# Will this change to a Trainium2 kernel pass its check?

The kernel runs 3 model parts in a row (falcon3, mt5d, qwen306) on the 8 cores of one Trainium2 chip. It is written with Tile and Bass and kept as a source tree under src/, which a build step joins into one file. The check builds it, runs it in the instruction-level simulator with the race detector on, and compares the outputs with a reference. The source before the change passes.

## The change

~~~diff
--- a/src/mt5d/cross.py
+++ b/src/mt5d/cross.py
@@ -74,6 +74,7 @@
     product = lambda i, tiles, n: out.product(k, out.side_by_side(k.bank[BANKS[i]], n, PARTS[i][0][0]), w, mix, tiles, 24 * PARTS[i][1], n, first=False)
     k.P.wait(*p.w_in["wo"], *p.w_in["wcq"])
     full = [k.P.up(product(u, PARTS[u][0], 144)) for u in range(3)]
+    p.mix_arrived = full[0]
     h_in, kept, sq = [], [], []
     for u in range(3):
         h_in.append(stream(k, u, full[u]))
--- a/src/qwen306/qkv.py
+++ b/src/qwen306/qkv.py
@@ -5,7 +5,8 @@
 def take_x(k, A):
     p = k.q
     b = k.bank[A]
-    k.V.wait(added(k, b[:, 0:96], lambda s: k.m.next_in[:, s, :]))
+    p.x_arrived = added(k, b[:, 0:96], lambda s: k.m.next_in[:, s, :])
+    k.V.wait(p.x_arrived)
     k.dve.tensor_copy(p.x0[:, 0:6, :], b[:, 0:96].rearrange("p (i n) -> p i n", i=6))
     p.x_in = k.V.up(k.dve.tensor_copy(p.x0[:, 6:8, :], b[:, 0:32].rearrange("p (i n) -> p i n", i=2)))
     p.norm.begin(p.x0[:], "qwen306_g_a", p.x_in, p.h)
--- a/src/schedule.py
+++ b/src/schedule.py
@@ -41,7 +41,7 @@
     for t in range(2):
         with Section(k):
             if t == 0:
-                k.w.hold_sent(p.mix[0])
+                k.w.hold_sent(p.mix[1])
                 load.gate_up(k, 0, "up", 0, 1)
             wo.run(k, t)
         wo.send(k, t)
@@ -52,7 +52,7 @@
     wo.send_squares(k)
     wo.send_residual(k)
     with Section(k):
-        k.w.hold_sent(p.x1g[0])
+        k.w.hold_sent(p.x1g[1])
         k.w.depth = 4
         load.gate_up(k, 0, "up", 1, 2)
         load.gate_up(k, 1)
@@ -65,6 +65,7 @@
         down.first(k)
         down.product(k, (4, 5))
         m_load.self_attention(k, lambda i: load.down(k, 1, 4, ((0,), (1,), (2, 3))[i]))
+        load.down(k, 2, 4)
     down.send(k)
 def mt5d(k):
     p = k.m
@@ -80,20 +81,13 @@
     with Section(k):
         k.w.hold(p.norm.factors(k.bank[5]))
         m_load.cross_attention(k)
+        m_load.head_rows(k, "co")
         down.product(k, (9,))
     qkv.send_factors(k)
     with Section(k):
         down.product(k, (7, 10))
     with Section(k):
         m_attention.run(k)
-        k.w.hold(p.mix_in)
-        m_load.head_rows(k, "co")
-        q_load.keys(k, 0, 4)
-        m_load.paired(k, "gate", "w_gate")
-        m_load.paired(k, "up", "w_up")
-        load.down(k, 2, 4)
-        q_load.keys(k, 4, 8)
-        m_load.plain(k, "down", "w_down")
     m_attention.send(k)
     down.send_rest(k, 0, 160)
     with Section(k):
@@ -107,9 +101,14 @@
         q_qkv.gains(k)
     with Section(k):
         cross.run(k)
-        k.w.hold(*out.parts(k, "wco", (0, 1, 2, 5)))
+        k.w.hold(p.mix_arrived)
+        q_load.keys(k, 0, 4)
+        m_load.paired(k, "gate", "w_gate")
+        m_load.paired(k, "up", "w_up")
+        m_load.plain(k, "down", "w_down")
+        q_load.keys(k, 4, 8)
         q_load.front(k, "q")
-        q_load.front(k, "kv")
+        out.parts(k, "wco", (0, 1, 2, 5))
     out.send(k)
     with Section(k):
         k.turner.run(k, 7, (4, 6, 7))
@@ -121,16 +120,14 @@
     qkv.send(k, p.h)
     with Section(k):
         k.w.hold(p.norm.factors(k.bank[6]))
-        q_load.values(k, 0, 2)
+        q_load.front(k, "kv")
         tables(k, GELU)
         down.product(k, (14, 15))
     qkv.send_factors(k)
     with Section(k):
         k.turner.run(k, 6, (4, 5, 7))
     with Section(k):
-        k.w.hold(m_ffn.run(k))
-        q_load.values(k, 2, 8)
-        q_load.rest(k)
+        m_ffn.run(k)
     m_ffn.send_next(k)
     out.send(k)
 def qwen306(k):
@@ -141,6 +138,9 @@
     down.send_rest(k, 160, 368)
     with Section(k):
         q_qkv.take_x(k, 4)
+        k.w.hold(p.x_arrived)
+        q_load.values(k, 0, 8)
+        q_load.rest(k)
         warm(k, 7, 4)
         q_qkv.run(k, 4, 5, 6, 3)
         warm(k, 7, 5)
~~~

## Review

The diff moves weight loads between sections of schedule.py and swaps several holds. The first question is how the sections of src/schedule.py stand in order around the first hunks, up to the start of mt5d.

~~~text
$ cat -n src/schedule.py | sed -n '1,80p'
1	from src.common.consts import Consts
2	from src.common.exchange import Exchange
3	from src.common.kernel import Kernel
4	from src.common.lines import Section
5	from src.common.norms import Columns
6	from src.common.warm import warm
7	from src.falcon3 import attention, down, ffn, front, load, plan, reduce, wo
8	from src.mt5d import attention as m_attention, config as m_config, cross, ffn as m_ffn, load as m_load, memory, out, plan as m_plan, qkv, reduce as m_reduce
9	from src.qwen306 import attention as q_attention, cache, config as q_config, ffn as q_ffn, load as q_load, plan as q_plan, qkv as q_qkv
10	LN_EXP, SILU, GELU = "natural_log_exp_and_others", "silu_and_others", "gelu_apprx_tanh_and_others"
11	def tables(k, name):
12	    k.act.preload_act_table_set(name)
13	def falcon3(k):
14	    p = k.f
15	    with Section(k):
16	        tables(k, LN_EXP)
17	        k.w.depth = 6
18	        load.x(k)
19	        k.c.make(k)
20	        load.gain(k)
21	        load.turn_rows(k)
22	        k.c.load(k)
23	        k.rank = k.pool.partition_id()
24	        load.own_x(k)
25	        k.c.load_core(k)
26	        load.qkv(k)
27	        k.sp_rank = k.sp.partition_id()
28	        k.head = k.sp_rank % m_config.ACTIVE
29	        load.wo(k)
30	        load.gate_up(k, 0, "gate")
31	        k.c.make_rest(k)
32	        front.run(k)
33	    attention.send(k, 0)
34	    with Section(k):
35	        attention.second(k)
36	    attention.send(k, 1)
37	    with Section(k):
38	        k.c.turn_cols(k, k.bank[6])
39	        front.own_x(k)
40	        warm(k, 4, 11)
41	    for t in range(2):
42	        with Section(k):
43	            if t == 0:
44	                k.w.hold_sent(p.mix[0])
45	                load.gate_up(k, 0, "up", 0, 1)
46	            wo.run(k, t)
47	        wo.send(k, t)
48	    with Section(k):
49	        wo.squares(k)
50	        wo.residual(k)
51	        warm(k, 4, 14)
52	    wo.send_squares(k)
53	    wo.send_residual(k)
54	    with Section(k):
55	        k.w.hold_sent(p.x1g[0])
56	        k.w.depth = 4
57	        load.gate_up(k, 0, "up", 1, 2)
58	        load.gate_up(k, 1)
59	        ffn.start(k)
60	        for group in (2, 3):
61	            load.gate_up(k, group)
62	        load.down(k, 0, 4)
63	        k.w.depth = 6
64	        ffn.finish(k, lambda: tables(k, SILU))
65	        down.first(k)
66	        down.product(k, (4, 5))
67	        m_load.self_attention(k, lambda i: load.down(k, 1, 4, ((0,), (1,), (2, 3))[i]))
68	    down.send(k)
69	def mt5d(k):
70	    p = k.m
71	    with Section(k):
72	        qkv.gained(k, ("wq", "wk", "wv"), "mt5d_g_a")
73	        down.others(k, 6)
74	        down.product(k, (6,))
75	    with Section(k):
76	        tables(k, LN_EXP)
77	        p.norm.square(p.y0[:], reduce.add_up(k, 0, 4))
78	        down.product(k, (8,), by_dve=True)
79	    qkv.send(k, p.y0)
80	    with Section(k):
~~~

Lines 1-80 show the falcon3 order and the start of mt5d: load.down(k, 2, 4) would follow the self-attention loads, before down.send. Following the other hunks of the diff, what does the rest of src/schedule.py run between the old and new places of the loads?

~~~text
$ cat -n src/schedule.py | sed -n '80,159p'
80	    with Section(k):
81	        k.w.hold(p.norm.factors(k.bank[5]))
82	        m_load.cross_attention(k)
83	        down.product(k, (9,))
84	    qkv.send_factors(k)
85	    with Section(k):
86	        down.product(k, (7, 10))
87	    with Section(k):
88	        m_attention.run(k)
89	        k.w.hold(p.mix_in)
90	        m_load.head_rows(k, "co")
91	        q_load.keys(k, 0, 4)
92	        m_load.paired(k, "gate", "w_gate")
93	        m_load.paired(k, "up", "w_up")
94	        load.down(k, 2, 4)
95	        q_load.keys(k, 4, 8)
96	        m_load.plain(k, "down", "w_down")
97	    m_attention.send(k)
98	    down.send_rest(k, 0, 160)
99	    with Section(k):
100	        qkv.gained(k, ("wcq",), "mt5d_g_c")
101	        cross.residual(k)
102	        memory.turn(k, range(5), (3, 4, 5, 6, 3))
103	        memory.keys(k, (4, 5))
104	        memory.take_values(k, 6, 4, 5, memory.values(k, 6, 4, 5), k.V, k.dve.tensor_copy)
105	        reduce.copy(k)
106	        q_attention.zeros(k)
107	        q_qkv.gains(k)
108	    with Section(k):
109	        cross.run(k)
110	        k.w.hold(*out.parts(k, "wco", (0, 1, 2, 5)))
111	        q_load.front(k, "q")
112	        q_load.front(k, "kv")
113	    out.send(k)
114	    with Section(k):
115	        k.turner.run(k, 7, (4, 6, 7))
116	        down.product(k, (11, 12))
117	    with Section(k):
118	        out.take(k, 5, p.x[:])
119	        p.norm.begin(p.x[:], "mt5d_g_m", p.x_in, p.h)
120	        down.product(k, (13,), by_dve=True)
121	    qkv.send(k, p.h)
122	    with Section(k):
123	        k.w.hold(p.norm.factors(k.bank[6]))
124	        q_load.values(k, 0, 2)
125	        tables(k, GELU)
126	        down.product(k, (14, 15))
127	    qkv.send_factors(k)
128	    with Section(k):
129	        k.turner.run(k, 6, (4, 5, 7))
130	    with Section(k):
131	        k.w.hold(m_ffn.run(k))
132	        q_load.values(k, 2, 8)
133	        q_load.rest(k)
134	    m_ffn.send_next(k)
135	    out.send(k)
136	def qwen306(k):
137	    p = k.q
138	    with Section(k):
139	        tables(k, LN_EXP)
140	        k.turner.run(k, 3, (4, 5, 6))
141	    down.send_rest(k, 160, 368)
142	    with Section(k):
143	        q_qkv.take_x(k, 4)
144	        warm(k, 7, 4)
145	        q_qkv.run(k, 4, 5, 6, 3)
146	        warm(k, 7, 5)
147	        q_attention.scores(k, 4, 5, 6)
148	        warm(k, 7, 7)
149	        q_attention.turned(k, 4, 5, 6)
150	        q_attention.mixed(k, 4)
151	        q_ffn.parts(k, p.wo, p.mix, 2, 2, p.part[0], p.mix_in, p.w_in["wo"])
152	    q_ffn.send(k, p.sum1, p.part[0])
153	    with Section(k):
154	        k.w.hold_sent(p.part[0])
155	        q_load.plain(k, "down", "w_down")
156	        m_reduce.run(k, (3, 4))
157	        reduce.rows(k, (5, 6), reduce.add_up(k, 1, 1))
158	    y0_in = reduce.send(k)
159	    y1_in = m_reduce.send(k)
~~~

The diff changes holds, and its moved loads need memory that other tiles may occupy. The question is where hold, hold_sent and depth are defined, and what places a tile in memory.

~~~text
$ grep -rnE 'def hold|def hold_sent|\.depth|def place|\bat=|\.over\(|release|\.free\(|alloc' src
src/schedule.py:17:        k.w.depth = 6
src/schedule.py:56:        k.w.depth = 4
src/schedule.py:63:        k.w.depth = 6
src/qwen306/ffn.py:21:    k.V.wait(columns(k, b, p.up, p.h, 3, 8, 16, plain, at=48), factor)
src/qwen306/qkv.py:23:    full = columns(k, b, p.wk, p.h, 1, 8, 16, plain, at=32)
src/common/products.py:4:def columns(k, bank, w, src, tiles, depth, tokens, how=pairs, at=0):
src/common/arena.py:15:        self.slab = nc.alloc_sbuf_tensor("slab", [128, self.total], mybir.dt.uint8)
src/common/arena.py:17:        self.bank = [nc.alloc_psum_tensor(f"bank{i}", [128, 512], F32) for i in range(8)]
src/common/arena.py:19:    def place(self, name, shape, dtype, at, live):
src/common/arena.py:26:        t = self.nc.alloc_sbuf_tensor_at(name, list(shape), dtype, offset=self.base + at)
src/common/arena.py:29:    def region(self, name, at=0.0, size=None):
src/common/lines.py:3:        self.k, self.sem, self.n, self.base, self.clocks = k, k.tc.alloc_semaphore(name), 0, 0, {}
src/common/stream.py:7:        self.depth, self.marks, self.held = 4, [], []
src/common/stream.py:11:        if len(self.marks) >= self.depth:
src/common/stream.py:12:            self.line.wait(self.marks[-self.depth])
src/common/stream.py:19:    def hold(self, *marks):
src/common/stream.py:21:    def hold_sent(self, tensor):
src/mt5d/memory.py:23:def values(k, bank, lo, hi, at=0):
src/mt5d/qkv.py:14:def product(k, w, b, at=0):
src/build.py:181:    def place(name):
~~~

The rest of schedule.py shows a hold before most moved loads, and the grep points to src/common/stream.py and src/common/arena.py. How do hold, hold_sent and depth bind the loads?

~~~text
$ cat -n src/common/stream.py | sed -n '1,50p'
1	from src.common.lines import Counter
2	DEPTH = 6
3	class Stream:
4	    def __init__(self, k):
5	        self.k, self.line = k, k.S
6	        self.slots = [Counter(k, f"w{i}") for i in range(DEPTH)]
7	        self.depth, self.marks, self.held = 4, [], []
8	    def load(self, tensor, dst, src):
9	        slot = self.slots[len(self.marks) % DEPTH]
10	        self.line.wait((slot, slot.n))
11	        if len(self.marks) >= self.depth:
12	            self.line.wait(self.marks[-self.depth])
13	        mark = slot.up(self.line.eng.dma_start(out=dst, in_=src), 16, self.line)
14	        self.marks.append(mark)
15	        for touched in ((tensor.name, True), *self.held):
16	            self.k.section.touch(mark, *touched)
17	        self.held = []
18	        return mark
19	    def hold(self, *marks):
20	        self.line.wait(*marks)
21	    def hold_sent(self, tensor):
22	        sp = self.line.eng
23	        sp.clobber_nop([sp.lower_ap(tensor[:])])
24	        self.held.append((tensor.name, True))
25	class Batch:
26	    def __init__(self, k, name, line):
27	        self.k, self.count, self.tensors, self.line = k, Counter(k, name), set(), line
28	    def load(self, tensor, dst, src):
29	        self.count.up(self.line.eng.dma_start(out=dst, in_=src), 16, self.line)
30	        self.tensors.add(tensor.name)
31	    def close(self):
32	        mark = (self.count, self.count.n)
33	        for name in self.tensors:
34	            self.k.section.touch(mark, name, True)
35	        return mark
~~~

Every moved load writes a tile whose place in the slab is set through the arena. Which regions do the plans give to the tiles, among them those of qwen306?

~~~text
$ grep -rnE 'place\(|region\(|t\(\"|live' src
src/qwen306/plan.py:6:        B = a.region("B1")
src/qwen306/plan.py:9:        self.kT = a.region("A", 24).take("q_kT", [128, 16, 512], BF16, (M_CO, Q_ATT))
src/qwen306/plan.py:10:        C = a.region("C")
src/qwen306/plan.py:12:        self.sum1 = a.region("X").take("q_sum1", [128, 8, 128], BF16, (M_CO, Q_OUT))
src/qwen306/plan.py:13:        self.sum2 = a.region("B0", 29.5).take("q_sum2", [128, 8, 128], BF16, (M_CO, Q_OUT))
src/qwen306/plan.py:14:        A = a.region("A")
src/qwen306/plan.py:21:        E = a.region("E", 0, 8)
src/qwen306/plan.py:22:        live = (M_CO, Q_OUT)
src/qwen306/plan.py:23:        self.qpad = E.take("q_qpad", [128, 16, 32], BF16, live)
src/qwen306/plan.py:24:        self.qrow = E.take("q_qrow", [128, 4, 32], BF16, live)
src/qwen306/plan.py:25:        self.x = E.take("q_x", [128, 8, 16], F32, live)
src/qwen306/plan.py:26:        self.x0 = E.take("q_x0", [128, 8, 16], BF16, live)
src/qwen306/plan.py:27:        self.h = E.take("q_h", [128, 8, 16], BF16, live)
src/qwen306/plan.py:28:        self.sq = E.take("q_sq", [128, 8, 16], BF16, live)
src/qwen306/plan.py:29:        self.r = E.take("q_r", [128, 16], F32, live)
src/qwen306/plan.py:30:        self.col = E.take("q_col", [16, 1], F32, live)
src/qwen306/plan.py:32:            E.take("q_" + n, [128, 48], F32, live) for n in ("u", "usq", "ur", "t", "gain", "gain_cos"))
src/qwen306/plan.py:33:        self.inv = E.take("q_inv", [128, 32], F32, live)
src/qwen306/plan.py:34:        self.k = E.take("q_k", [128, 16], BF16, live)
src/qwen306/plan.py:35:        self.v = E.take("q_v", [16, 128], BF16, live)
src/qwen306/plan.py:36:        self.s2 = E.take("q_s2", [128, 16], F32, live)
src/qwen306/plan.py:37:        self.small = E.take("q_small", [128, 8], F32, live)
src/qwen306/plan.py:38:        self.p = E.take("q_p", [128, 528], BF16, live)
src/qwen306/plan.py:39:        self.pT = E.take("q_pT", [128, 5, 32], BF16, live)
src/qwen306/plan.py:40:        self.mix = E.take("q_mix", [128, 2, 16], BF16, live)
src/qwen306/plan.py:41:        self.part = [E.take(f"q_part{i}", [128, 128], BF16, live) for i in range(2)]
src/qwen306/plan.py:42:        self.g = E.take("q_g", [128, 2, 48], F32, live)
src/qwen306/plan.py:43:        self.act = E.take("q_act", [128, 48], F32, live)
src/qwen306/plan.py:44:        self.hid = E.take("q_hid", [128, 3, 16], BF16, live)
src/qwen306/plan.py:45:        S = a.region("S", 13, 5)
src/common/arena.py:19:    def place(self, name, shape, dtype, at, live):
src/common/arena.py:23:            apart = at >= hi or end <= lo or live[0] > span[1] or span[0] > live[1]
src/common/arena.py:24:            assert apart, f"{name} {at}..{end} {live} meets {other} {lo}..{hi} {span}"
src/common/arena.py:25:        self.taken.append((name, at, end, live))
src/common/arena.py:29:    def region(self, name, at=0.0, size=None):
src/common/arena.py:38:    def take(self, name, shape, dtype, live):
src/common/arena.py:39:        t = self.arena.place(name, shape, dtype, self.at, live)
src/common/consts.py:18:        region = k.arena.region("K")
src/mt5d/plan.py:7:        A = a.region("A", 24, 15)
src/mt5d/plan.py:10:        A = a.region("A")
(87 lines in all)
~~~

The mt5d plan is imported by schedule.py line 8 as m_plan. Where in the slab does it place co, gate, up and down, and what offsets and lifetimes does it state?

~~~text
$ cat -n src/mt5d/plan.py | sed -n '1,60p'
1	from src.common.arena import BF16, F32
2	from src.common.stages import F_DOWN, F_DOWN2, F_FFN, F_FFN2, F_FRONT, M_CO, M_CROSS, M_FFN, M_MID, M_OUT, M_QKV, M_SELF, Q_ATT, Q_QKV
3	from src.mt5d.config import KEYS
4	class Plan:
5	    def __init__(self, a):
6	        self.w_in = {}
7	        A = a.region("A", 24, 15)
8	        self.mem = A.take("m_mem", [128, 5, 768], BF16, (F_DOWN, M_CROSS))
9	        self.memT = A.take("m_memT", [128, 6, 640], BF16, (F_DOWN, M_CROSS))
10	        A = a.region("A")
11	        self.wo = A.take("m_wo", [128, 6, 768], BF16, (F_FFN, M_CROSS))
12	        self.xs = A.take("m_xs", [128, 6, 192], F32, (M_MID, M_CROSS))
13	        self.xsq = a.region("A", 45.75).take("m_xsq", [128, 6, 192], BF16, (M_MID, M_CROSS))
14	        self.xh = a.region("E", 8).take("m_xh", [128, 6, 192], BF16, (M_MID, M_CROSS))
15	        D = a.region("D")
16	        for n in ("wck", "wcv", "wq", "wk", "wv", "wcq"):
17	            setattr(self, n, D.take("m_" + n, [128, 6, 128], BF16, (F_FRONT, M_CROSS)))
18	        self.wco = D.take("m_wco", [128, 768], BF16, (F_FRONT, M_CO))
19	        self.ck = D.take("m_ck", [128, 640], BF16, (F_FRONT, M_CROSS))
20	        self.cv = D.take("m_cv", [128, 5, 128], BF16, (F_FRONT, M_CROSS))
21	        B = a.region("B0")
22	        self.gate = B.take("m_gate", [128, 6, 256], BF16, (F_FFN2, M_FFN))
23	        self.up = B.take("m_up", [128, 6, 256], BF16, (F_FFN2, M_FFN))
24	        self.down = B.take("m_down", [128, 2, 768], BF16, (F_FFN2, M_FFN))
25	        self.h_all = B.take("m_h_all", [128, 8, 144], BF16, (M_QKV, M_FFN))
26	        self.r_all = B.take("m_r_all", [128, 8, 24], F32, (M_QKV, M_FFN))
27	        self.mix_all = B.take("m_mix_all", [128, 8, 192], BF16, (M_SELF, M_CROSS))
28	        self.part_in = B.take("m_part_in", [128, 8, 144], BF16, (M_SELF, Q_ATT))
29	        self.next_in = B.take("m_next_in", [128, 8, 96], BF16, (M_FFN, Q_QKV))
30	        self.part = B.take("m_part", [128, 8, 6, 24], BF16, (M_SELF, Q_ATT))
31	        self.next = B.take("m_next", [128, 6, 16], BF16, (M_FFN, Q_ATT))
32	        self.hid = B.take("m_hid", [128, 2, 192], BF16, (M_FFN, M_FFN))
33	        self.l_g, self.l_act = B.take("m_l_g", [128, 64], F32, (M_FFN, M_FFN)), B.take("m_l_act", [128, 32], F32, (M_FFN, M_FFN))
34	        self.l_hid = B.take("m_l_hid", [128, 2, 16], BF16, (M_FFN, M_FFN))
35	        self.g = [B.take(f"m_g{i}", [128, 2, 192], F32, (M_FFN, M_FFN)) for i in range(2)]
36	        self.act = [B.take(f"m_act{i}", [128, 192], F32, (M_FFN, M_FFN)) for i in range(2)]
37	        self.y1T = B.take("m_y1T", [128, 6, 24], BF16, (M_OUT, Q_ATT))
38	        self.y1r = B.take("m_y1r", [24, 768], BF16, (M_OUT, Q_ATT))
39	        S = a.region("S", 4, 4)
40	        live = (F_DOWN2, Q_ATT)
41	        self.y0 = S.take("m_y0", [128, 6, 24], BF16, live)
42	        self.x = S.take("m_x", [128, 6, 24], F32, live)
43	        self.h = S.take("m_h", [128, 6, 24], BF16, live)
44	        self.sq = S.take("m_sq", [128, 6, 24], BF16, live)
45	        self.r = S.take("m_r", [128, 24], F32, live)
46	        self.small = S.take("m_small", [128, 16], F32, live)
47	        self.qk = S.take("m_qk", [128, 2, 192], BF16, live)
48	        self.mix = S.take("m_mix", [128, 192], BF16, live)
49	        self.inv = S.take("m_inv", [128, 192], F32, live)
50	        self.memT_in, self.cv_in = [], []
51	        S = a.region("S", 13, 8)
52	        self.vT = S.take("m_vT", [128, 192], BF16, (M_QKV, M_SELF))
53	        self.v = S.take("m_v", [128, 2, 128], BF16, (M_QKV, M_SELF))
54	        self.p = [S.take(f"m_p{g}", [128, n], BF16, (M_SELF, M_SELF)) for g, n in enumerate(KEYS)]
55	        self.pT = [S.take(f"m_pT{g}", [128, -(-n // 128), 128], BF16, (M_SELF, M_SELF)) for g, n in enumerate(KEYS)]
56	        S = a.region("S", 13, 8)
57	        self.cp = [S.take(f"m_cp{g}", [128, 640], BF16, (M_CROSS, M_CROSS)) for g in range(3)]
58	        self.cpT = [S.take(f"m_cpT{g}", [128, 5, 128], BF16, (M_CROSS, M_CROSS)) for g in range(3)]
~~~

The hold is a wait on the stream's own line, hold_sent adds a clobber_nop on a tensor. In the mt5d plan region A opens with m_wo and m_xs, alive to M_CROSS. Which qwen306 tiles lie in the same region, at lines 4-21 of its plan?

~~~text
$ cat -n src/qwen306/plan.py | sed -n '1,50p'
1	from src.common.arena import BF16, F32
2	from src.common.stages import F_FFN2, M_CO, M_FFN, Q_ATT, Q_FFN, Q_OUT, Q_QKV
3	class Plan:
4	    def __init__(self, a):
5	        self.w_in = {}
6	        B = a.region("B1")
7	        self.v_past, self.k_rows = ([B.take(f"q_{n}{h}", [128, 2, 4, 128], BF16, (F_FFN2 + 1, last)) for h in range(8)]
8	                                    for n, last in (("v_past", Q_ATT), ("k_rows", Q_QKV)))
9	        self.kT = a.region("A", 24).take("q_kT", [128, 16, 512], BF16, (M_CO, Q_ATT))
10	        C = a.region("C")
11	        self.gate, self.up = (C.take("q_" + n, [128, 8, 384], BF16, (M_FFN, Q_FFN)) for n in ("gate", "up"))
12	        self.sum1 = a.region("X").take("q_sum1", [128, 8, 128], BF16, (M_CO, Q_OUT))
13	        self.sum2 = a.region("B0", 29.5).take("q_sum2", [128, 8, 128], BF16, (M_CO, Q_OUT))
14	        A = a.region("A")
15	        late = (M_CO, Q_OUT)
16	        self.wq = A.take("q_wq", [128, 8, 256], BF16, late)
17	        self.wk = A.take("q_wk", [128, 8, 128], BF16, late)
18	        self.wv = A.take("q_wv", [128, 8, 128], BF16, late)
19	        self.wo = A.take("q_wo", [128, 2, 1024], BF16, late)
20	        self.down = A.take("q_down", [128, 3, 1024], BF16, late)
21	        E = a.region("E", 0, 8)
22	        live = (M_CO, Q_OUT)
23	        self.qpad = E.take("q_qpad", [128, 16, 32], BF16, live)
24	        self.qrow = E.take("q_qrow", [128, 4, 32], BF16, live)
25	        self.x = E.take("q_x", [128, 8, 16], F32, live)
26	        self.x0 = E.take("q_x0", [128, 8, 16], BF16, live)
27	        self.h = E.take("q_h", [128, 8, 16], BF16, live)
28	        self.sq = E.take("q_sq", [128, 8, 16], BF16, live)
29	        self.r = E.take("q_r", [128, 16], F32, live)
30	        self.col = E.take("q_col", [16, 1], F32, live)
31	        self.u, self.usq, self.ur, self.t, self.gain, self.gain_cos = (
32	            E.take("q_" + n, [128, 48], F32, live) for n in ("u", "usq", "ur", "t", "gain", "gain_cos"))
33	        self.inv = E.take("q_inv", [128, 32], F32, live)
34	        self.k = E.take("q_k", [128, 16], BF16, live)
35	        self.v = E.take("q_v", [16, 128], BF16, live)
36	        self.s2 = E.take("q_s2", [128, 16], F32, live)
37	        self.small = E.take("q_small", [128, 8], F32, live)
38	        self.p = E.take("q_p", [128, 528], BF16, live)
39	        self.pT = E.take("q_pT", [128, 5, 32], BF16, live)
40	        self.mix = E.take("q_mix", [128, 2, 16], BF16, live)
41	        self.part = [E.take(f"q_part{i}", [128, 128], BF16, live) for i in range(2)]
42	        self.g = E.take("q_g", [128, 2, 48], F32, live)
43	        self.act = E.take("q_act", [128, 48], F32, live)
44	        self.hid = E.take("q_hid", [128, 3, 16], BF16, live)
45	        S = a.region("S", 13, 5)
46	        self.y2T = S.take("q_y2T", [128, 8, 16], BF16, (Q_FFN, Q_OUT))
47	        self.y2r = S.take("q_y2r", [16, 1024], BF16, (Q_FFN, Q_OUT))
~~~

Some of the moved loads are calls of q_load, imported at schedule.py line 9; the others are calls of m_load and load. Which tile does each of keys, values, front and rest write, and on which stream?

~~~text
$ cat -n src/qwen306/load.py | sed -n '1,60p'
1	def paired(k, name, source):
2	    dst = getattr(k.q, name)
3	    src = k.ins["qwen306_" + source].rearrange("(c p m) n -> p c (m n)", p=128, m=2)
4	    k.q.w_in[name] = [k.w.load(dst, dst[:].rearrange("p (c m) n -> p c (m n)", m=2), src)]
5	def plain(k, name, source):
6	    dst = getattr(k.q, name)
7	    k.q.w_in[name] = [k.w.load(dst, dst[:], k.ins["qwen306_" + source].rearrange("(k p) n -> p k n", p=128))]
8	def past(k, name, source, lo, hi):
9	    src = k.ins[source].rearrange("b o (p t) d -> p (b o) (t d)", p=128)
10	    for h in range(lo, hi):
11	        dst = getattr(k.q, name)[h]
12	        mark = k.w.load(dst, dst[:].rearrange("p b t d -> p b (t d)"), src[:, 2 * h:2 * h + 2, :])
13	        k.q.w_in.setdefault(name, []).append(mark)
14	def keys(k, lo, hi):
15	    past(k, "k_rows", "qwen306_k_past", lo, hi)
16	def front(k, names):
17	    for n in names:
18	        paired(k, "w" + n, "w_" + n)
19	def values(k, lo, hi):
20	    past(k, "v_past", "qwen306_v_past", lo, hi)
21	def rest(k):
22	    plain(k, "wo", "w_o")
23	    paired(k, "gate", "w_gate")
24	    paired(k, "up", "w_up")
~~~

The diff records full[0] as p.mix_arrived in src/mt5d/cross.py. Which reads of wo come after full[0] on the PE?

~~~text
$ cat -n src/mt5d/cross.py | sed -n '1,80p'
1	from src.common import norms, softmax
2	from src.common.kernel import ACT, ALU, X, ds
3	from src.mt5d import attention, memory, out
4	from src.mt5d.config import DIM, GROUPS, HALVES, OWN, SCALE
5	PARTS = (((0, 1), 0, 6), ((2, 3), 0, 6), ((4, 5), 0, 6), (tuple(range(6)), 6, 2))
6	BANKS = (0, 1, 2, 7)
7	R, MINUS = 12, 14
8	def part(i):
9	    tiles, core, n = PARTS[i]
10	    return slice(tiles[0], tiles[-1] + 1), slice(24 * core, 24 * core + 24 * n)
11	def residual(k):
12	    for (tiles, core, n), bank in zip(PARTS, BANKS):
13	        for i in tiles:
14	            at = 24 * n * (i - tiles[0])
15	            mm = k.pe.matmul(k.bank[bank][:, at:at + 24 * n].rearrange("p (r n) -> p r n", r=n), k.c.ident[:],
16	                             k.m.h_all[:, core:core + n, 24 * i:24 * i + 24], start=i == tiles[0], stop=False, skip_group_check=True)
17	    k.P.up(mm)
18	def product_of(k, i):
19	    tiles, _, n = PARTS[i]
20	    return k.bank[BANKS[i]][:, 0:24 * n * len(tiles)].rearrange("p (i n) -> p i n", n=24 * n)
21	def stream(k, i, full):
22	    k.A.wait(full)
23	    return k.A.up(k.act.copy(k.m.xh[(slice(None), *part(i))], product_of(k, i)))
24	def keep(k, i, after):
25	    k.V.wait(after)
26	    return k.V.up(k.dve.tensor_copy(k.m.xs[(slice(None), *part(i))], product_of(k, i)))
27	def squares(k, i, h_in):
28	    at = (slice(None), *part(i))
29	    k.A.wait(h_in)
30	    return k.A.up(k.act.activation(k.m.xsq[at], k.m.xh[at], ACT.Square))
31	def own(k, after):
32	    k.G.wait(*after)
33	    k.m.x_in = k.G.up(k.pool.tensor_copy(k.m.x[:], k.m.xs[:, :, ds(k.rank * OWN, OWN)]))
34	def q(k, t, bank, tiles):
35	    p = k.m
36	    lo, n = HALVES[t]
37	    for j in tiles:
38	        mm = k.pe.matmul(bank[:, 0:n], p.wcq[:, j, :], p.xh[:, j, lo:lo + n], start=j == 0, stop=j == 5)
39	    return mm
40	def sums(k, t, bank, after):
41	    p = k.m
42	    lo, n = HALVES[t]
43	    k.P.wait(*after)
44	    for row in range(0, 128, n):
45	        for j in range(6):
46	            mm = k.pe.matmul(bank[row:row + n, 0:1], p.xsq[:, j, lo:lo + n], k.c.ones[:, 0:1], start=j == 0, stop=j == 5)
47	    return k.P.up(mm)
48	def scores(k, g):
49	    p = k.m
50	    for head, token, n, row in GROUPS[g]:
51	        half = slice(64 * head, 64 * head + 64)
52	        for bank, lo, hi in ((g, 0, 512), (3 + g, 512, 640)):
53	            mm = k.pe.matmul(k.bank[bank][row:row + n, 0:hi - lo], p.qk[half, 0, token:token + n], p.ck[half, lo:hi], start=True, stop=True)
54	    return k.P.up(mm)
55	def maxima(k, g, full, factor):
56	    p = k.m
57	    m, m2, r, minus = (p.small[:, i:i + 1] for i in (g, 3 + g, R + g // 2, MINUS + g // 2))
58	    k.V.wait(full)
59	    k.dve.reduce_max(m, k.bank[g][:], X)
60	    last = k.V.up(k.dve.reduce_max(m2, k.bank[3 + g][:, 0:128], X))
61	    if g != 1:
62	        k.V.wait(factor)
63	        last = k.V.up(k.dve.tensor_scalar(minus, r, -1.0, None, ALU.mult))
64	    k.V.wait(last)
65	    return k.V.up(k.dve.scalar_tensor_tensor(m, m, m2, minus, ALU.max, ALU.mult))
66	def exps(k, g, ready):
67	    p = k.m
68	    m, scale = (p.small[:, i:i + 1] for i in (g, R + g // 2))
69	    softmax.exps(k, p.cp[g][:, 0:512], k.bank[g][:], m, scale, ready)
70	    return softmax.exps(k, p.cp[g][:, 512:640], k.bank[3 + g][:, 0:128], m, scale, ready)
71	def run(k):
72	    p = k.m
73	    mix, w = p.mix_all, p.wo
74	    product = lambda i, tiles, n: out.product(k, out.side_by_side(k.bank[BANKS[i]], n, PARTS[i][0][0]), w, mix, tiles, 24 * PARTS[i][1], n, first=False)
75	    k.P.wait(*p.w_in["wo"], *p.w_in["wcq"])
76	    full = [k.P.up(product(u, PARTS[u][0], 144)) for u in range(3)]
77	    h_in, kept, sq = [], [], []
78	    for u in range(3):
79	        h_in.append(stream(k, u, full[u]))
80	        kept.append(keep(k, u, h_in[u]))
~~~

m_wo lies at A+0 to 9216 (6*768*2 bytes) and q_wq at A+0 to 4096 (8*256*2): they share bytes. k_rows and v_past lie in B1. full[0] is the first of three products over wo at line 76, so full[1] and full[2] read it after mix_arrived. Which products over wo are left at lines 80-110?

~~~text
$ cat -n src/mt5d/cross.py | sed -n '80,115p'
80	        kept.append(keep(k, u, h_in[u]))
81	        if u < 2:
82	            sq.append(squares(k, u, h_in[u]))
83	    k.P.wait(h_in[1])
84	    q(k, 0, k.bank[6], range(4))
85	    product(3, (0, 1, 2), 48)
86	    k.P.wait(h_in[2])
87	    q_in = k.P.up(q(k, 0, k.bank[6], (4, 5)))
88	    full = k.P.up(product(3, (3, 4, 5), 48))
89	    sq.append(squares(k, 2, h_in[2]))
90	    k.A.wait(q_in)
91	    q_in = k.A.up(k.act.activation(p.qk[:, 0, 0:128], k.bank[6][:, 0:128], ACT.Copy, scale=SCALE))
92	    factor = norms.rsqrt(k, p.small[:, R:R + 1], k.bank[5][:, 0:1], DIM, sums(k, 0, k.bank[5], sq))
93	    h_in.append(stream(k, 3, full))
94	    late = squares(k, 3, h_in[3])
95	    k.P.wait(q_in, *kept[:2])
96	    ready = [maxima(k, 0, scores(k, 0), factor)]
97	    kept.append(keep(k, 3, h_in[3]))
98	    second = scores(k, 1)
99	    memory.values(k, 6, 0, 2)
100	    k.P.wait(kept[3])
101	    q_in = k.P.up(q(k, 1, k.bank[7], range(6)))
102	    ready.append(maxima(k, 1, second, factor))
103	    k.V.wait(q_in)
104	    q_in = k.V.up(k.dve.tensor_scalar(p.qk[:, 0, 128:192], k.bank[7][:, 0:64], SCALE, None, ALU.mult))
105	    read, factor = norms.power(k, p.small[:, R + 1:R + 2], k.bank[5][:, 0:1], DIM, sums(k, 1, k.bank[5], [late, factor]))
106	    values = memory.values(k, 6, 2, 4, 256)
107	    k.P.wait(q_in, read, kept[2])
108	    ready.append(maxima(k, 2, scores(k, 2), factor))
109	    memory.take_values(k, 6, 0, 4, values, k.V, k.dve.tensor_copy)
110	    own(k, kept)
111	    done = [exps(k, g, ready[g]) for g in range(3)]
112	    turn = lambda g: attention.turned(k, p.cp[g], p.cpT[g], [(g, 0, k.V, k.dve.tensor_copy)] + [(3 + g, 2, k.A, k.act.copy)] * (g == 2), done[g])
113	    weigh = lambda g: attention.weighed(k, g, p.cv, p.cpT[g], 640, turns[g])
114	    turns = [turn(0), turn(1)]
115	    k.P.wait(*p.cv_in)
~~~

cross.py lines 75-76 build three marks full and only the first would be held. The hazard is q_wq over m_wo. Does src/common/lines.py, which stream.py imports Counter from, order a load inside a Section against reads by the PE in any other way?

~~~text
$ cat -n src/common/lines.py | sed -n '1,80p'
1	class Counter:
2	    def __init__(self, k, name):
3	        self.k, self.sem, self.n, self.base, self.clocks = k, k.tc.alloc_semaphore(name), 0, 0, {}
4	        k.counters.append(self)
5	    def up(self, ins, by=1, line=None):
6	        ins.then_inc(self.sem, by)
7	        self.n += by
8	        self.clocks[self.n] = dict(line.seen)
9	        return self, self.n
10	def implies(mark, other):
11	    (who, n), (c, m) = mark, other
12	    return n >= m if who is c else who.clocks[n].get(c, 0) >= m
13	class Line(Counter):
14	    def __init__(self, k, eng, name):
15	        super().__init__(k, name)
16	        self.eng, self.seen, self.name, self.open = eng, {}, name, set()
17	    def up(self, ins):
18	        mark = super().up(ins, 1, self)
19	        for touched in self.open:
20	            self.k.section.touch(mark, *touched)
21	        self.open = set()
22	        return mark
23	    def wait(self, *marks):
24	        for m in marks:
25	            if m is None:
26	                continue
27	            who, n = m
28	            if n > who.base and n > self.seen.get(who, 0):
29	                self.eng.wait_ge(who.sem, n - who.base)
30	                for c, v in (*who.clocks[n].items(), (who, n)):
31	                    self.seen[c] = max(v, self.seen.get(c, 0))
32	class Engine:
33	    def __init__(self, line):
34	        self.line = line
35	    def __getattr__(self, name):
36	        method, line = getattr(self.line.eng, name), self.line
37	        def call(*args, **kw):
38	            named = (("out" if i == 0 else "", a) for i, a in enumerate(args))
39	            for key, a in (*named, *kw.items()):
40	                if hasattr(a, "tensor"):
41	                    line.open.add((a.tensor.name, key in ("out", "accum_out")))
42	            return method(*args, **kw)
43	        return call
44	class Section:
45	    def __init__(self, k):
46	        self.k, self.done, self.last = k, {}, {}
47	    def __enter__(self):
48	        for c in self.k.counters:
49	            c.base = c.n
50	        self.body = self.k.tc.tile_critical(done=self.done)
51	        self.body.__enter__()
52	        self.k.section = self
53	        return self
54	    def touch(self, mark, name, writes):
55	        who, n = mark
56	        self.last.setdefault((name, writes), {})[who] = n
57	    def marks(self, name):
58	        found = dict(self.last.get((name, True), {}))
59	        if not (found and name in self.k.arena.constants):
60	            for who, n in self.last.get((name, False), {}).items():
61	                found[who] = max(n, found.get(who, 0))
62	        found = list(found.items())
63	        return [m for m in found if not any(implies(o, m) for o in found if o is not m)]
64	    def __exit__(self, *exc):
65	        if exc[0] is None:
66	            for c in self.k.counters:
67	                if c.n > c.base:
68	                    self.done[c.sem, c.n - c.base] = []
69	                assert not getattr(c, "open", None), f"{c.name}: no mark behind the uses of {c.open}"
70	            for name in dict.fromkeys(name for name, _ in self.last):
71	                for who, n in self.marks(name):
72	                    self.done.setdefault((who.sem, n - who.base), []).append(self.k.arena.tensors[name][:])
73	        self.k.section = None
74	        return self.body.__exit__(*exc)
~~~

The diff also issues the falcon3 load.down(k, 2, 4) before down.send, without the hold on mix_in. Which region does the falcon3 plan give to down group 2, and which falcon3 tiles share it?

~~~text
$ grep -rnE 'region\(|take\("?f?|def down|def gate_up|k\.w\.load|\.down\b|w_in\[' src/falcon3
src/falcon3/down.py:15:    return k.pe.matmul(k.bank[i % 4][:, 0:n], p.down[part][:, j, pairs(i - DOWN[part])], p.hid[:, j, 0:n], start=j == 0, stop=j == 7)
src/falcon3/down.py:20:            mm = k.pe.matmul(b[:, 64 * i:64 * i + 64], p.down[0][:, j, pairs(i)], p.hid[:, j, 192:256], start=i == 0 and j == 0, stop=j == 7,
src/falcon3/front.py:70:    k.P.wait(p.w_in[name][h])
src/falcon3/front.py:79:    k.P.wait(p.w_in["v"][h], p.plain_in, p.rbc_in[0])
src/falcon3/plan.py:8:        A = a.region("A")
src/falcon3/plan.py:9:        self.x_rows = A.take("f_x_rows", [128, 2, 2048], BF16, EARLY)
src/falcon3/plan.py:10:        self.xT = A.take("f_xT", [128, 16, 256], BF16, EARLY)
src/falcon3/plan.py:11:        self.wq, self.wk, self.wv = (A.take(f"f_w{n}", [128, 16, 256], BF16, EARLY) for n in "qkv")
src/falcon3/plan.py:12:        self.wo = A.take("f_wo", [128, 16, 256], BF16, (F_FRONT, F_WO2))
src/falcon3/plan.py:13:        B = a.region("B0"), a.region("B1")
src/falcon3/plan.py:14:        self.gate, self.up = ([r.take(f"f_{n}{g}", [128, 4, 1024], BF16, (F_FRONT, F_FFN)) for g in range(4)] for r, n in zip(B, ("gate", "up")))
src/falcon3/plan.py:15:        C = a.region("C")
src/falcon3/plan.py:17:        self.down = [C.take(f"f_down{i}", [128, 8, 128 * (DOWN[i + 1] - DOWN[i])], BF16, (F_FFN, M_CO)) for i in range(3)]
src/falcon3/plan.py:18:        self.x_gained = a.region("C").take("f_x_gained", [128, 2, 256], F32, (F_FRONT, F_WO2))
src/falcon3/plan.py:19:        E = a.region("E")
src/falcon3/plan.py:20:        self.mix_all = [E.take(f"f_mix_all{t}", [128, 8, 256], BF16, (F_ATT, F_WO2)) for t in range(2)]
src/falcon3/plan.py:21:        self.x1_all = [E.take(f"f_x1_all{t}", [128, 8, 256], BF16, (F_WO, F_FFN2)) for t in range(2)]
src/falcon3/plan.py:22:        self.x1_own = E.take("f_x1_own", [128, 8, 64], BF16, (F_WO2, Q_FFN))
src/falcon3/plan.py:23:        self.ssq_all = E.take("f_ssq_all", [8, 256], F32, (F_WO, F_FFN))
src/falcon3/plan.py:24:        self.part_in = [a.region(r, at).take(f"f_part_in{i}", [128, 8, n], BF16, live) for i, (r, at, n, live) in enumerate((
src/falcon3/plan.py:26:        self.part = [a.region("E", 8 + 2.25 * i).take(f"f_part{i}", [128, 8, n], BF16, (F_DOWN, last)) for i, (n, last) in enumerate((
src/falcon3/plan.py:28:        self.junk = a.region("E", 8).take("f_junk", [128, 2048], BF16, EARLY)
src/falcon3/plan.py:29:        S = a.region("S", 0, 8)
src/falcon3/plan.py:30:        self.q, self.k, self.v = (S.take(f"f_{n}", [128, 2, 256], BF16, (F_FRONT, F_ATT)) for n in "qkv")
src/falcon3/plan.py:31:        self.mix = [S.take(f"f_mix{t}", [128, 256], BF16, (F_ATT, F_WO2)) for t in range(2)]
src/falcon3/plan.py:32:        self.x_ownT = S.take("f_x_ownT", [128, 2, 256], BF16, (F_FRONT, F_WO2))
src/falcon3/plan.py:33:        self.rbc = S.take("f_rbc", [128, 256], F32, (F_FRONT, F_FFN2))
src/falcon3/plan.py:34:        self.small = S.take("f_small", [128, 16], F32, (F_FRONT, F_FFN))
src/falcon3/plan.py:35:        F = a.region("S", 8, 9)
src/falcon3/plan.py:36:        self.t1, self.t2 = (F.take(f"f_t{i}", [128, 2, 256], F32, EARLY) for i in (1, 2))
src/falcon3/plan.py:37:        self.tables = F.take("f_tables", [128, 2, 256], F32, EARLY)
src/falcon3/plan.py:38:        self.cos_rows, self.sin_rows = (F.take(f"f_{n}_rows", [128, 2, 128], BF16, EARLY) for n in ("cos", "sin"))
src/falcon3/plan.py:39:        self.diag = F.take("f_diag", [128, 2, 128], F32, EARLY)
src/falcon3/plan.py:40:        self.gain, self.gain_raw = F.take("f_gain", [128, 16], F32, EARLY), F.take("f_gain_raw", [128, 16], BF16, EARLY)
src/falcon3/plan.py:41:        W = a.region("S", 8, 8)
src/falcon3/plan.py:42:        self.x1f = [W.take(f"f_x1f{t}", [128, 2, 128], F32, (F_WO, F_FFN)) for t in range(2)]
src/falcon3/plan.py:43:        self.x1g = [W.take(f"f_x1g{t}", [128, 256], BF16, (F_WO, F_FFN)) for t in range(2)]
src/falcon3/plan.py:44:        self.sq = [W.take(f"f_sq{t}", [128, 256], BF16, (F_WO, F_WO2)) for t in range(2)]
src/falcon3/plan.py:45:        self.x1b = W.take("f_x1b", [128, 8, 64], BF16, (F_WO, F_FFN))
src/falcon3/plan.py:46:        self.ssq = W.take("f_ssq", [1, 256], F32, (F_WO, F_FFN))
(60 lines in all)
~~~

cross.py lines 83-88 show products over wo left after full[0]; lines.py orders marks inside a Section by explicit waits, and its exit reports marks to Tile as done. The falcon3 plan puts down in region C and gate and up in B0 and B1; it does not show which reads precede group 2. The question is what the check reports for q_wq over m_wo.

## Verdict

1. The change replaces the hold on out.parts before q_load.front(k, "q") by a hold on p.mix_arrived, which is full[0] of cross.py line 76.
2. mt5d/plan.py lines 10-11 place m_wo first in region A, 6*768*2 = 9216 bytes. qwen306/plan.py lines 14-16 place q_wq first in region A, 8*256*2 = 4096 bytes. They share bytes 0 to 4096.
3. Before, the loading line waited for marks of out.parts, issued after cross.run and so behind its products over wo on the PE.
4. Now it waits for the first product. The products for u = 1 and 2 (line 76) and product(3, ...) at lines 85 and 88 read m_wo later, the last two behind h_in[1] and h_in[2].
5. stream.py lines 10-12 add waits for earlier loads alone. Their marks carry no later PE mark. Eleven loads of its Section stand ahead of q_wq, which delays it but orders nothing. lines.py shows explicit waits inside a Section, and its exit list concerns what comes after. cross.run and the load share one Section.
6. k_rows lie in B1, mt5d gate, up and down in B0, away from m_wo. The earlier load.down(k, 2, 4) writes region C; its readers and neighbours were not all read, so it stays open, as do the two hold_sent changes and the values behind x_arrived. They weigh less.
7. The write of q_wq and the later reads of m_wo are unordered: a data race.

Forecast: data race.

## The check

~~~text
tile_stack_falcon3_mt5d_qwen306.py: 41 modules, 1866 lines
E   concourse.bass_interp.WorkerRaceCondition: Worker process crashed during simulation: 1 (exit code 1), 2 (exit code 1), 3 (exit code 1), 4 (exit code 1), 5 (exit code 1), 6 (exit code 1), 7 (exit code 1), 8 (exit code 1)
E   Worker 1 raised bass_rust.RaceCondition: Single-core race (core 0)
E   WRITE(timed_kernel/q_wq_254) without proper synchronization with prior op READ(timed_kernel/m_wo_177) which is PE instruction #1067, but this WRITE is only synchronized with PE instructions through #1038. The current op is SDMA packets on HWDGE queue of SP (qSPDynamicHW) engines 0,1,2,3,4,5,6,7,8,9,10,11,12,13,14,15 (#55 on engine 0).
E   Prior Instruction I-2090 :  PE Matmult out=[dt.float32@bank7_set:[[512, 128], [1, 48]]] in=[dt.bfloat16@timed_kernel/m_mix_all_195_set+144:[[1536, 128], [1, 48]], dt.bfloat16@timed_kernel/m_wo_177_set:[[4608, 128], [2, 128]]] start_tensor_calc=False stop_tensor_calc=False tile_size=(128, 128) tile_position=(0, 0)  layer=timed_kernel
E   Current Instruction I-2345 :  SP DMACopy wait:S[w1]>=144 out=[dt.bfloat16@timed_kernel/q_wq_254_set:[[2048, 128], [512, 4], [1, 512]]] in=[dt.bfloat16@qwen306_w_q_set:[[512, 128], [65536, 4], [1, 512]]] queue=qSPDynamicHW mode=Copy oob_is_err=True cce_op=AluOpType.bypass single_packet=False ant_dge_precooked=True  update:S[w1]+=16 layer=timed_kernel
E   Prior READ AP: PhysicalAccessPattern(ap=[[4608, 128], [2, 128]], offset=0, dtype=dt.bfloat16, dynamic_ap_info=None, memref='timed_kernel/m_wo_177', memsetref='timed_kernel/m_wo_177_set', shape_register=None, bass_ap=None)
E   Current WRITE AP: PhysicalAccessPattern(ap=[[2048, 128], [512, 4], [1, 512]], offset=0, dtype=dt.bfloat16, dynamic_ap_info=None, memref='timed_kernel/q_wq_254', memsetref='timed_kernel/q_wq_254_set', shape_register=None, bass_ap=None)
E   Shadow view of prior READ:1315
E   Shadow view of current WRITE:1508
E   Prior Instruction Traceback:
E     File "test_sim_stack_falcon3_mt5d_qwen306.py", line 1161, in test_tile_stack_falcon3_mt5d_qwen306
E       _rtest()
E     File "test_sim_stack_falcon3_mt5d_qwen306.py", line 867, in test_tile_stack_falcon3_mt5d_qwen306
E       _ret = tile_stack_falcon3_mt5d_qwen306_kernel(tc, ins, outs)
E     File "src/main.py:6, in tile_stack_falcon3_mt5d_qwen306_kernel
E       schedule__run(tc, ins, outs)
E     File "src/schedule.py:192, in schedule__run
E       schedule__mt5d(k)
E     File "src/schedule.py:103, in schedule__mt5d
E       mt5d_cross__run(k)
E     File "src/mt5d/cross.py:86, in mt5d_cross__run
E       product(3, (0, 1, 2), 48)
E     File "src/mt5d/cross.py:74, in <lambda>
E       product = lambda i, tiles, n: mt5d_out__product(k, mt5d_out__side_by_side(k.bank[mt5d_cross__BANKS[i]], n, mt5d_cross__PARTS[i][0][0]), w, mix, tiles, 24 * mt5d_cross__PARTS[i][1], n, first=False)
E     File "src/mt5d/out.py:7, in mt5d_out__product
E       mm = k.pe.matmul(out(i), w[:, c, common_tokens__pairs(i)], mix[:, c, lo:lo + n], start=first and i == tiles[0] and c == 0, stop=c == 5,
E     File "src/common/lines.py:42, in call
E       return method(*args, **kw)
E   Current Instruction Traceback:
E     File "test_sim_stack_falcon3_mt5d_qwen306.py", line 1161, in test_tile_stack_falcon3_mt5d_qwen306
E       _rtest()
E     File "test_sim_stack_falcon3_mt5d_qwen306.py", line 867, in test_tile_stack_falcon3_mt5d_qwen306
E       _ret = tile_stack_falcon3_mt5d_qwen306_kernel(tc, ins, outs)
E     File "src/main.py:6, in tile_stack_falcon3_mt5d_qwen306_kernel
E       schedule__run(tc, ins, outs)
E     File "src/schedule.py:192, in schedule__run
E       schedule__mt5d(k)
E     File "src/schedule.py:110, in schedule__mt5d
E       qwen306_load__front(k, "q")
E     File "src/qwen306/load.py:18, in qwen306_load__front
...
E     File "src/common/stream.py:13, in load
E       mark = slot.up(self.line.eng.dma_start(out=dst, in_=src), 16, self.line)
E   caused by RuntimeError: in instruction I-2345: OpDebugInfo(OpDebugInfoData { op_name: None, tensorizer_id: None, filename: Some("tile_stack_falcon3_mt5d_qwen306.py"), lineno: Some(134), bass_funcname: Some("common_stream__Stream.load"), kernel_name: Some("test_tile_stack_falcon3_mt5d_qwen306:timed_kernel"), 
E   (The other workers' errors are in this exception's `raised`, and on stderr.)
1 failed
~~~

## Finding the cause

The check reports the write of q_wq against the PE read of m_wo from cross.py line 86, product(3, (0, 1, 2), 48), with the write ordered up to PE instruction 1038 and the read at 1067. Which lines of src/ read wo or call product in mt5d, so that the last read in the cross section is known?

~~~text
$ grep -rnE '\bp\.wo\b|\bm\.wo\b|product\(|mix_arrived|wo_read' src/mt5d
src/mt5d/cross.py:73:    mix, w = p.mix_all, p.wo
src/mt5d/cross.py:74:    product = lambda i, tiles, n: out.product(k, out.side_by_side(k.bank[BANKS[i]], n, PARTS[i][0][0]), w, mix, tiles, 24 * PARTS[i][1], n, first=False)
src/mt5d/cross.py:76:    full = [k.P.up(product(u, PARTS[u][0], 144)) for u in range(3)]
src/mt5d/cross.py:77:    p.mix_arrived = full[0]
src/mt5d/cross.py:86:    product(3, (0, 1, 2), 48)
src/mt5d/cross.py:89:    full = k.P.up(product(3, (3, 4, 5), 48))
src/mt5d/ffn.py:7:        full = qkv.product(k, w[:, :, 128 * m:128 * m + 128], k.bank[m], 192 * i)
src/mt5d/qkv.py:14:def product(k, w, b, at=0):
src/mt5d/qkv.py:27:    product(k, p.wq, k.bank[0])
src/mt5d/qkv.py:28:    p.qk_in = factored(k, p.qk[:], k.bank[0], 2, product(k, p.wk, k.bank[0], 192))
src/mt5d/qkv.py:29:    p.vT_in = factored(k, p.vT[:].unsqueeze(1), k.bank[1], 1, product(k, p.wv, k.bank[1]))
src/mt5d/out.py:4:def product(k, out, w, mix, tiles, lo, n, first=True):
~~~

The grep over src/mt5d shows the products over wo at cross.py lines 76, 86 and 89, the last under one mark, full of line 89. The question for the check is whether holding q_load.front(k, "q") for that mark removes the reported race and whether anything else fails behind it.

The message names the DMA write of q_wq against the PE read of m_wo in product(3, (0, 1, 2), 48), cross.py line 86. Both tiles start at offset 0 of region A: m_wo takes 9216 bytes, q_wq 4096. Apart from earlier loads, the load is held for p.mix_arrived alone, full[0] of line 76, the first of the three products over wo of that line. The products for u = 1 and 2 follow on the PE, and those of lines 86 and 89 later still. The detector finds the write ordered behind PE instruction 1038, and the read is 1067. The change set it off by replacing k.w.hold(*out.parts(...)) with k.w.hold(p.mix_arrived) ahead of q_load.front(k, "q"): the removed marks of out.parts lay behind every one of these products in PE order.

~~~diff
--- a/src/mt5d/cross.py
+++ b/src/mt5d/cross.py
@@ -86,7 +86,7 @@
     product(3, (0, 1, 2), 48)
     k.P.wait(h_in[2])
     q_in = k.P.up(q(k, 0, k.bank[6], (4, 5)))
-    full = k.P.up(product(3, (3, 4, 5), 48))
+    full = p.wo_read = k.P.up(product(3, (3, 4, 5), 48))
     sq.append(squares(k, 2, h_in[2]))
     k.A.wait(q_in)
     q_in = k.A.up(k.act.activation(p.qk[:, 0, 0:128], k.bank[6][:, 0:128], ACT.Copy, scale=SCALE))
--- a/src/schedule.py
+++ b/src/schedule.py
@@ -107,6 +107,7 @@
         m_load.paired(k, "up", "w_up")
         m_load.plain(k, "down", "w_down")
         q_load.keys(k, 4, 8)
+        k.w.hold(p.wo_read)
         q_load.front(k, "q")
         out.parts(k, "wco", (0, 1, 2, 5))
     out.send(k)
~~~

The race between q_wq and m_wo should go away, since the load then waits for the PE mark behind the last product over wo. The wait cannot block, as no PE work before that mark needs the held load. The check likely passes; the earlier load.down(k, 2, 4) and the hold_sent changes remain unproved until the run.

~~~text
tile_stack_falcon3_mt5d_qwen306.py: 41 modules, 1867 lines
Relative error of output 0 in the simulator: 4.505e-03
Relative error of output 1 in the simulator: 7.315e-03
Relative error of output 2 in the simulator: 7.254e-03
1 passed
~~~

The fix was run again with one part left out at a time (lines of the changed kernel):
- src/mt5d/cross.py:89: needed; without it: E   AttributeError: 'mt5d_plan__Plan' object has no attribute 'wo_read'
- src/schedule.py:110: needed; without it: E   concourse.bass_interp.WorkerRaceCondition: Worker process crashed during simulation: 1 (exit code 1), 3 (exit code 1), 5 (exit code 1), 6 (exit code 1), 7 (exit code 1), 8 (exit code 1)

## Why

In the changed src/schedule.py, q_load.front(k, "q") writes q_wq after k.w.hold(p.mix_arrived), the mark of the first product over m_wo in src/mt5d/cross.py. Both tiles start at offset 0 of region A, and later products in the same Section still read m_wo. The first run raised RaceCondition: the write was synchronized with PE instructions through #1038, while the read by product(3, (0, 1, 2), 48) was #1067. With a hold on p.wo_read, the mark of the last product over m_wo, the kernel passed; without that hold, WorkerRaceCondition returned. In these runs the load of q_wq over m_wo raced when held for the first product reading m_wo, and passed when held for the last, or, before the change, for the marks of out.parts, issued after cross.run.

Read before the verdict: src/schedule.py:1-80, src/schedule.py:80-159, src/common/stream.py:1-50, src/mt5d/plan.py:1-60, src/qwen306/plan.py:1-50, src/qwen306/load.py:1-60, src/mt5d/cross.py:1-80, src/mt5d/cross.py:80-115, src/common/lines.py:1-80.
